# Will this change to a Trainium2 kernel pass its check?

The kernel runs 3 model parts in a row (bertl, mixerl, mpt1b) on the 8 cores of one Trainium2 chip. It is written with Tile and Bass and kept as a source tree under src/, which a build step joins into one file. The check builds it, runs it in the instruction-level simulator with the race detector on, and compares the outputs with a reference. The source before the change passes.

## The change

~~~diff
--- a/src/bertl/attention.py
+++ b/src/bertl/attention.py
@@ -11,21 +11,20 @@
     s.dve.wait(k.free[7])
 def project(k):
     flips = lambda tiles, dve: chain(*(inproj.flip_tile(k, j, dve) for j in tiles))
-    run(flips(range(3), True))
+    run(flips(range(4), True))
     columns(k)
     run(inproj.queries_keys(k, 0, 0, dve=True))
-    run(flips((3, 4), True))
+    run(flips((4, 5), True))
     run(inproj.queries_keys(k, 0, 320, dve=True))
     other = scores.both(k, 0, ((0, 4), (4, 1)))
-    weave(flips((5, 6, 7), False), other)
+    weave(flips((6, 7, 8, 9), False), other)
+    scores.rows(k) if k.rows_due else None
     weave(inproj.queries_keys(k, 1, 0), other)
-    weave(flips((8, 9), False), other)
     run(other)
     scores.rows(k)
-    last = inproj.queries_keys(k, 1, 320)
-    run(last, 3)
-    scores.rows(k)
-    run(last)
+    run(inproj.queries_keys(k, 1, 320))
+    while k.rows_due:
+        scores.rows(k)
     other = scores.both(k, 1, ((0, 1), (1, 4)))
     weave(inproj.values(k, 0), other)
     scores.rows(k)
--- a/src/bertl/loads.py
+++ b/src/bertl/loads.py
@@ -8,13 +8,12 @@
     k.stream.load(k.a[vecs], loads, queue)
 def head(k):
     a, ins, load, act = k.a, k.ins, k.stream.load, k.nc.scalar
+    vectors(k, "vecs0", VECS, act)
     for j in range(2 * BLOCK):
         load(a[f"x{j}"], [(a[f"x{j}"][:], ins["bertl_x"][j * 128 : (j + 1) * 128, :])], act if j == 1 else None)
         if j in (1, 2, 4):
             n = {1: "q", 2: "k", 4: "v"}[j]
             load(a["w" + n], [(a["w" + n][:], ins["bertl_w_" + n][:, :].rearrange("(p k) m -> p k m", k=8))], act)
-        if j == 3:
-            vectors(k, "vecs0", VECS, act)
     load(a["bv"], [(a["bv"][:], ins["bertl_b_v"][:].unsqueeze(0).broadcast_to([128, 128]))], act)
 def own_rows(k):
     a = k.a
--- a/src/bertl/plan.py
+++ b/src/bertl/plan.py
@@ -5,9 +5,9 @@
     "wo": (34816, (128, 8, 1024), BF, 0, 1),
     "hi": (34816, (96, 1024), BF, 2, 3),
     "lo": (36864, (96, 1024), BF, 2, 3),
-    "hidB": (38912, (128, 4, 4, 128), BF, 3, 4),
+    "hidB": (38912, (128, 4, 4, 128), BF, 3, 3),
     "wu": (51200, (128, 8, 512), BF, 0, 3),
-    "wd": (59392, (128, 4, 1024), BF, 0, 4),
+    "wd": (59392, (128, 4, 1024), BF, 0, 3),
     "recvA": (86016, (128, 8, 96), BF, 0, 1),
     "recvB": (87552, (128, 8, 64), BF, 0, 1),
     "y0B": (86016, (64, 1024), BF, 4, 5),
--- a/src/mixerl/plan.py
+++ b/src/mixerl/plan.py
@@ -13,8 +13,8 @@
     "h": (187904, (96, 1024), BF, 3, 3),
     "h1": (189952, (128, 4, 128), BF, 3, 3),
     "o2": (190976, (128, 6, 128), BF, 3, 3),
-    "n1": (196096, (96, 1024), BF, 3, 4),
-    "n1T": (203264, (128, 2, 8, 48), BF, 3, 4),
+    "n1": (196096, (96, 1024), BF, 3, 3),
+    "n1T": (206848, (128, 2, 8, 48), BF, 3, 4),
     "alln0": (88576, (128, 8, 8, 48), BF, 3, 4),
     "alln1": (94720, (128, 8, 8, 48), BF, 3, 4),
     "mhid0": (109056, (128, 4, 3, 128), BF, 4, 4),
--- a/src/mpt1b/plan.py
+++ b/src/mpt1b/plan.py
@@ -7,12 +7,13 @@
     "pn": (117248, (96, 1024), BF, 5, 5),
     "pnT": (119296, (128, 8, 32), BF, 5, 5),
 }
-for _i in range(4):
-    PLAN[f"pwd{_i}"] = (34816 + 8192 * _i, (128, 8, 512), BF, 5, 5)
+for _i, _at in enumerate((187904, 196096, 51200, 59392)):
+    PLAN[f"pwd{_i}"] = (_at, (128, 8, 512), BF, 4, 5)
 for _i in range(2):
     PLAN[f"pwu{_i}"] = (150016 + 16384 * _i, (128, 16, 512), BF, 2, 5)
 for _i in range(8):
     PLAN[f"prp{_i}"] = (100864 + 1024 * _i, (128, 512), BF, 5, 5)
     PLAN[f"ppart{_i}"] = (109056 + 1024 * _i, (128, 512), BF, 5, 5)
-    PLAN[f"y2_{_i}"] = (67584 + 1024 * _i, (16, 512), BF, 5, 5)
+for _i in range(2):
+    PLAN[f"y2_{_i}"] = (67584 + 4096 * _i, (16, 2048), BF, 5, 5)
 
--- a/src/mpt1b/rows.py
+++ b/src/mpt1b/rows.py
@@ -47,7 +47,7 @@
         full = s.pe.mark(nc.tensor.matmul(bank, lhsT=a["s16"][:], rhs=a[f"prp{i}"][:], start=False, stop=True))
         line = s.dve if i % 2 else s.act
         line.wait(full)
-        e = line.mark((nc.vector.tensor_copy if i % 2 else nc.scalar.copy)(out=a[f"y2_{i}"][:], in_=bank))
+        e = line.mark((nc.vector.tensor_copy if i % 2 else nc.scalar.copy)(out=a[f"y2_{g}"][:, 512 * n : 512 * n + 512], in_=bank))
         s.ends(full, a["ident"], a["y1"], a["s16"], a[f"prp{i}"])
-        s.ends(e, a[f"y2_{i}"], a.pairs[2 + i % 4 // 2])
+        s.ends(e, a[f"y2_{g}"], a.pairs[2 + i % 4 // 2])
 
--- a/src/schedule.py
+++ b/src/schedule.py
@@ -21,8 +21,7 @@
     k = Ctx(tc, ins, outs)
     k.a = Arena(tc.nc, plan_of([plan.PLAN, bertl_plan.PLAN, mixerl_plan.PLAN, mpt1b_plan.PLAN]))
     k.sems, k.stream = Sems(tc), stream.Stream(k)
-    k.every = [tc.nc.dram_tensor(f"every{i}", list(o.shape), BF) for i, o in enumerate(outs[:2])]
-    k.pieces = [tc.nc.dram_tensor(f"piece{i}", [128, 512], BF) for i in range(len(PIECES))]
+    k.every = [tc.nc.dram_tensor(f"every{i}", list(o.shape), BF) for i, o in enumerate(outs)]
     with tc.manual_schedule():
         tc.nc.scalar.preload_act_table_set("natural_log_exp_and_others")
         bertl_loads.head(k)
@@ -74,23 +73,21 @@
         rows.norm_b(k)
         for m in range(4):
             up(k, "wu", "allxA0", "hidA0", m, "bertl")
-            if m == 2:
-                k.stream.use(stream.HEAD)
-                k.stream.gate()
-                mpt1b_loads.up(k)
         rows.flip_b(k)
         link.gather(a["allxB"][:], a["x1TB"][:], "R p k t -> S p R k t")
         rows.keep(k, "A")
-        for j in range(3):
-            mlp.down(k, a["wd"], a["hidA0"], j, a[f"part{j}"])
+        up(k, "wu", "allxA1", "hidA1", 0, "bertl")
+        k.stream.use(stream.HEAD)
+        k.stream.gate()
+        mpt1b_loads.up(k)
+        for j in range(6):
+            mlp.down(k, a["wd"], a[f"hidA{j // 3}"], j % 3, a[f"part{j}"])
             send_part(k, link, f"rp{j}", f"part{j}")
-        for m in range(4):
-            up(k, "wu", "allxA1", "hidA1", m, "bertl")
-        for j in range(3, 6):
-            mlp.down(k, a["wd"], a["hidA1"], j - 3, a[f"part{j}"])
-            send_part(k, link, f"rp{j}", f"part{j}")
-        rows.keep(k, "B")
-        up(k, "wu", "allxB", "hidB", 0, "bertl")
+            if j < 3:
+                up(k, "wu", "allxA1", "hidA1", j + 1, "bertl")
+            if j == 4:
+                rows.keep(k, "B")
+                up(k, "wu", "allxB", "hidB", 0, "bertl")
         rows.add_up(k, "A", [0, 1, 2, 3, 4], residual=True)
         up(k, "wu", "allxB", "hidB", 1, "bertl")
         rows.add_up(k, "A", [5])
@@ -99,14 +96,16 @@
         link.scatter(a["ht"][:], a["h"][:], "R (j q) (S c) -> S (R q) j c", S=8, q=16)
         for m in range(2, 4):
             up(k, "wu", "allxB", "hidB", m, "bertl")
+        warm(k, 4, 0)
         for j in (6, 7):
             mlp.down(k, a["wd"], a["hidB"], j - 6, a[f"part{j}"])
-        warm(k, 18, 0)
+        warm(k, 14, 0)
         tokens.up(k)
         tokens.down(k)
         link.scatter(a["ot"][:], a["o2"][:], "R (S q) j c -> S (j q) (R c)", S=8, q=16)
         mlp.down(k, a["wd"], a["hidB"], 2, a["part8"])
-        warm(k, 18, 0)
+        mlp.down(k, a["wd"], a["hidB"], 3, a["part9"])
+        warm(k, 12, 0)
         channels.norm(k)
 def third_link(k):
     a = k.a
@@ -116,44 +115,44 @@
         for c in range(2):
             link.gather(a[f"alln{c}"][:], a["n1T"][:, c], "R p k t -> S p R k t", hold=True)
         channels.keep(k)
-        mlp.down(k, a["wd"], a["hidB"], 3, a["part9"])
-        warm(k, 10, 0)
+        warm(k, 16, 0)
         for j in range(6, 10):
             send_part(k, link, f"rp{j}", f"part{j}")
         rows_out(k, link, 0, 0, 6, a["y0A"][:])
         folds = iter(range(16))
-        for c in range(2):
-            for m in range(4):
-                up(k, "cwu", f"alln{c}", f"mhid{c}", m, "mixerl")
+        for m in range(4):
+            up(k, "cwu", "alln0", "mhid0", m, "mixerl")
+            mpt1b_rows.fold(k, next(folds))
+            if m == 1:
+                k.stream.gate()
+                mpt1b_loads.down(k)
+        up(k, "cwu", "alln1", "mhid1", 0, "mixerl")
+        for j in range(6):
+            mlp.down(k, a["cwd"], a[f"mhid{j // 3}"], j % 3, a[f"mpart{j}"])
+            send_part(k, link, f"mrp{j}", f"mpart{j}")
+            for _ in range(2):
                 mpt1b_rows.fold(k, next(folds))
-                if (c, m) == (0, 3):
-                    k.stream.gate()
-                    mpt1b_loads.down(k)
-            for j in range(3 * c, 3 * c + 3):
-                mlp.down(k, a["cwd"], a[f"mhid{c}"], j % 3, a[f"mpart{j}"])
-                send_part(k, link, f"mrp{j}", f"mpart{j}")
-                if j < 4:
-                    for _ in range(2):
-                        mpt1b_rows.fold(k, next(folds))
-                if j == 3:
-                    rows.add_up(k, "B", [6, 7, 8, 9])
-                if j == 4:
-                    channels.begin(k, 0, [0, 1, 2])
+            if j < 3:
+                up(k, "cwu", "alln1", "mhid1", j + 1, "mixerl")
+            if j == 3:
+                rows.add_up(k, "B", [6, 7, 8, 9])
+            if j == 4:
+                channels.begin(k, 0, [0, 1, 2])
         channels.finish(k, 0, [3], lambda made: mpt1b_rows.norm(k, made))
         rows.second_norm(k, "B")
 def fourth_link(k):
     a = k.a
-    every = [k.every[0][768:1280, :], k.every[1][:, :], *(p[:, :] for p in k.pieces)]
+    every = [k.every[0][768:1280, :], k.every[1][:, :], k.every[2][:, :]]
     with Link(k, "mpt", 19, [a[n][:] for n in ("palln", *(f"prp{i}" for i in range(8)))] + every) as link:
         mpt1b_rows.flip(k)
         link.gather(a["palln"][:], a["pnT"][:], "R p k t -> S p R k t", hold=True)
-        channels.finish(k, 1, [4, 5])
-        warm(k, 10, 0)
-        rows_out(k, link, 0, 6, 10, a["y0B"][:])
-        rows_out(k, link, 1, 0, 6, a["y1"][:])
+        warm(k, 16, 0)
         for m in range(8):
             mlp.up(k, a[f"pwu{m // 4}"], a["palln"], a["phid"], m, None, 0, wm=m % 4)
             if m == 1:
+                channels.finish(k, 1, [4, 5])
+                rows_out(k, link, 0, 6, 10, a["y0B"][:])
+                rows_out(k, link, 1, 0, 6, a["y1"][:])
                 k.stream.gate()
                 copy_out(k, 0, range(10))
                 copy_out(k, 1, range(6))
@@ -164,14 +163,18 @@
                 finish_piece(k, link, i - LAG)
         for i in range(len(PIECES) - LAG, len(PIECES)):
             finish_piece(k, link, i)
+def y2_rows(k, g, cols):
+    return (t[128 * g : 128 * g + 128, cols].rearrange("(j r q) c -> j r q c", r=8, q=8) for t in (k.every[2], k.outs[2]))
 def finish_piece(k, link, i):
     g, n = PIECES[i]
     mpt1b_rows.finish(k, i)
-    out = k.outs[2][128 * g : 128 * g + 128, 512 * n : 512 * n + 512]
-    dst, out = (t.rearrange("(j r q) c -> j r q c", r=8, q=8) for t in (k.pieces[i][:, :], out))
-    home.send(k, link, lambda r: dst[:, r], k.a[f"y2_{i}"][:])
-    with k.tc.If(k.pid == 0):
-        for j in range(2):
-            k.nc.sync.dma_start(out=out[j, 0], in_=k.a[f"y2_{i}"][8 * j : 8 * j + 8, :])
-            k.nc.sync.dma_start(out=out[j, 1:], in_=dst[j, 1:])
+    dst, _ = y2_rows(k, g, slice(512 * n, 512 * n + 512))
+    home.send(k, link, lambda r: dst[:, r], k.a[f"y2_{g}"][:, 512 * n : 512 * n + 512])
+    if n >= 2:
+        cols = slice(0, 1536) if n == 2 else slice(1536, 2048)
+        src, out = y2_rows(k, g, cols)
+        with k.tc.If(k.pid == 0):
+            for j in range(2):
+                k.nc.sync.dma_start(out=out[j, 0], in_=k.a[f"y2_{g}"][8 * j : 8 * j + 8, cols])
+                k.nc.sync.dma_start(out=out[j, 1:], in_=src[j, 1:])
 
~~~

## Review

The diff moves flip_tile and queries_keys in project(k) of src/bertl/attention.py and calls scores.rows under k.rows_due. Which lines of src/ define or use flip_tile, queries_keys, rows_due, both and k.free, so that the wait chain around the new order can be followed?

~~~text
$ grep -rnE 'flip_tile|queries_keys|rows_due|def both|def rows|k\.free|def weave|def run|xT|def values' src
src/bertl/inproj.py:3:def flip_tile(k, j, dve=True):
src/bertl/inproj.py:5:    x, out = a[f"x{j}"], a[f"xT{j // 5}"]
src/bertl/inproj.py:11:        s.pe.wait(k.free[i])
src/bertl/inproj.py:19:            k.free[i] = s.dve.mark(nc.vector.tensor_copy(out=dst, in_=src))
src/bertl/inproj.py:22:            k.free[i] = s.act.mark(nc.scalar.copy(out=dst, in_=src))
src/bertl/inproj.py:23:        k.xt_ready[j].append(k.free[i])
src/bertl/inproj.py:28:def queries_keys(k, b, c0, dve=False):
src/bertl/inproj.py:34:        s.pe.wait(k.free[i], *(m for j in range(5 if c0 else 3) for m in k.xt_ready[5 * b + j]))
src/bertl/inproj.py:36:            mm = nc.tensor.matmul(bank, lhsT=a[w][:, n, :], rhs=a[f"xT{b}"][:, n, c0 : c0 + 320], start=n == 0, stop=n == 7)
src/bertl/inproj.py:50:        k.free[i] = [k.qk_ready[b, 0], k.qk_ready[b, 1]]
src/bertl/inproj.py:52:def values(k, b):
src/bertl/inproj.py:57:        s.pe.wait(k.free[i], *(m for j in range(5) for m in k.xt_ready[5 * b + j]))
src/bertl/inproj.py:60:                lhsT = a[f"xT{b}"][:, f, (t0 + t) * 128 : (t0 + t + 1) * 128]
src/bertl/inproj.py:68:        k.free[i] = s.dve.mark(nc.vector.tensor_tensor(out=dst, in0=src, in1=bias, op=ALU.add))
src/bertl/inproj.py:69:        k.v_ready[b] = k.free[i]
src/bertl/probs.py:13:    s.pe.wait(k.free[2 * i], *(k.row_ready[5 * b + t] for t in range(t0, t0 + n)))
src/bertl/probs.py:18:    k.free[2 * i] = k.free[2 * i + 1] = e
src/bertl/probs.py:24:    s.pe.wait(e, k.free[bank], k.free[bank + 1], k.v_ready[b])
src/bertl/probs.py:44:        k.free[bank + h] = k.rec_free = s.dve.mark(nc.vector.tensor_tensor(out=out[hp], in0=i0, in1=i1, op=ALU.mult))
src/bertl/rows.py:40:    k.free[2 * pair] = k.free[2 * pair + 1] = m
src/bertl/plan.py:17:    "xT0": (129536, (128, 8, 640), BF, 0, 0),
src/bertl/plan.py:18:    "xT1": (139776, (128, 8, 640), BF, 0, 0),
src/bertl/attention.py:9:    k.free[7] = s.dve.mark(nc.vector.tensor_copy(out=a["cols0"][:], in_=out))
src/bertl/attention.py:10:    s.act.wait(k.free[7])
src/bertl/attention.py:11:    s.dve.wait(k.free[7])
src/bertl/attention.py:13:    flips = lambda tiles, dve: chain(*(inproj.flip_tile(k, j, dve) for j in tiles))
src/bertl/attention.py:16:    run(inproj.queries_keys(k, 0, 0, dve=True))
src/bertl/attention.py:18:    run(inproj.queries_keys(k, 0, 320, dve=True))
src/bertl/attention.py:21:    weave(inproj.queries_keys(k, 1, 0), other)
src/bertl/attention.py:25:    last = inproj.queries_keys(k, 1, 320)
src/bertl/attention.py:44:        names += ["xT0", "xT1", "ident", "wq", "wk", "wv", "vecs0", "cols0", "q0", "q1", "k0", "k1", "v", "bv", "nm", "part", "ls", "rec"]
src/bertl/scores.py:10:            s.pe.wait(k.free[6 + h], k.qk_ready[b, h])
src/bertl/scores.py:21:            k.free[6 + h] = s.dve.mark(nc.vector.tensor_reduce(out=out, in_=src, axis=AX.X, op=ALU.max))
src/bertl/scores.py:23:    s.dve.wait(k.free[6], k.free[7])
src/bertl/scores.py:26:    k.rows_due.append((b, i0, n, neg))
src/bertl/scores.py:27:def rows(k, bank=None):
src/bertl/scores.py:29:    b, i0, n, neg = k.rows_due.pop(0)
src/bertl/scores.py:31:    s.pe.wait(k.free[i], neg)
src/bertl/scores.py:38:    k.free[i] = line.mark(copy(out=a["q1"][0:1, cols], in_=a.bank(i)[0:1, : n * 128]))
src/bertl/scores.py:40:        k.row_ready[t] = k.free[i]
(49 lines in all)
~~~

The result gave queries_keys at src/bertl/inproj.py:28 and its waits on k.free and k.xt_ready at line 34. What banks do flip_tile and queries_keys take, which engines evacuate them, and what does line 50 store in k.free?

~~~text
$ cat -n src/bertl/inproj.py | sed -n '1,72p'
1	from src.bertl.config import COL
2	from src.common.ctx import ACT, ALU
3	def flip_tile(k, j, dve=True):
4	    nc, a, s = k.nc, k.a, k.s
5	    x, out = a[f"x{j}"], a[f"xT{j // 5}"]
6	    c = slice(j % 5 * 128, (j % 5 + 1) * 128)
7	    k.xt_ready[j] = []
8	    for half in range(2):
9	        i = 2 * (j % 2) + half
10	        bank = a.bank(i)
11	        s.pe.wait(k.free[i])
12	        for n in range(4):
13	            f = 4 * half + n
14	            mm = nc.tensor.matmul(bank[:, n * 128 : (n + 1) * 128], lhsT=x[:, f::8], rhs=a["ident"][:], start=True, stop=True)
15	        full = s.pe.mark(mm)
16	        src, dst = bank.rearrange("p (n t) -> p n t", n=4), out[:, 4 * half : 4 * half + 4, c]
17	        if half and dve:
18	            s.dve.wait(full)
19	            k.free[i] = s.dve.mark(nc.vector.tensor_copy(out=dst, in_=src))
20	        else:
21	            s.act.wait(full)
22	            k.free[i] = s.act.mark(nc.scalar.copy(out=dst, in_=src))
23	        k.xt_ready[j].append(k.free[i])
24	        yield
25	def turn(k):
26	    k.turns += 1
27	    return 4 + k.turns % 2
28	def queries_keys(k, b, c0, dve=False):
29	    nc, a, s = k.nc, k.a, k.s
30	    cols = slice(b * 640 + c0, b * 640 + c0 + 320)
31	    for w, bias, out in (("wq", "b_q", "q"), ("wk", "b_k", "k")):
32	        i = turn(k)
33	        bank = a.bank(i)[:, :320]
34	        s.pe.wait(k.free[i], *(m for j in range(5 if c0 else 3) for m in k.xt_ready[5 * b + j]))
35	        for n in range(8):
36	            mm = nc.tensor.matmul(bank, lhsT=a[w][:, n, :], rhs=a[f"xT{b}"][:, n, c0 : c0 + 320], start=n == 0, stop=n == 7)
37	            if n in (2, 5):
38	                yield
39	        full = s.pe.mark(mm)
40	        for h in range(2):
41	            hp = slice(64 * h, 64 * h + 64)
42	            col = a["cols0"][hp, COL[bias] : COL[bias] + 1]
43	            line = s.dve if h and dve else s.act
44	            line.wait(full)
45	            if h and dve:
46	                inst = nc.vector.tensor_scalar(out=a[out + "1"][hp, cols], in0=bank[hp], scalar1=col, scalar2=None, op0=ALU.add)
47	            else:
48	                inst = nc.scalar.activation(out=a[f"{out}{h}"][hp, cols], in_=bank[hp], func=ACT.Identity, bias=col)
49	            k.qk_ready[b, h] = line.mark(inst)
50	        k.free[i] = [k.qk_ready[b, 0], k.qk_ready[b, 1]]
51	        yield
52	def values(k, b):
53	    nc, a, s = k.nc, k.a, k.s
54	    for t0, n in ((0, 4), (4, 1)):
55	        i = turn(k)
56	        bank = a.bank(i)
57	        s.pe.wait(k.free[i], *(m for j in range(5) for m in k.xt_ready[5 * b + j]))
58	        for t in range(n):
59	            for f in range(8):
60	                lhsT = a[f"xT{b}"][:, f, (t0 + t) * 128 : (t0 + t + 1) * 128]
61	                mm = nc.tensor.matmul(bank[:, t * 128 : (t + 1) * 128], lhsT=lhsT, rhs=a["wv"][:, f, :], start=f == 0, stop=f == 7)
62	            if t < n - 1:
63	                yield
64	        s.dve.wait(s.pe.mark(mm))
65	        src = bank[:, : n * 128].rearrange("p (t h e) -> p t h e", t=n, h=2)
66	        bias = a["bv"][:].rearrange("p (h e) -> p h e", h=2).unsqueeze(1).broadcast_to([128, n, 2, 64])
67	        dst = a["v"][:, 5 * b + t0 : 5 * b + t0 + n, :].rearrange("p t (x e) -> p t x e", x=4)[:, :, 0:4:3, :]
68	        k.free[i] = s.dve.mark(nc.vector.tensor_tensor(out=dst, in0=src, in1=bias, op=ALU.add))
69	        k.v_ready[b] = k.free[i]
70	        yield
~~~

The grep also pointed to src/bertl/scores.py:10-40, where rows pops k.rows_due. When does both append to rows_due, and which bank and region does rows write, given that the changed project places its calls anew?

~~~text
$ cat -n src/bertl/scores.py | sed -n '1,42p'
1	from src.bertl.inproj import turn
2	from src.common.ctx import ALU, AX
3	def maxima(k, b, i0, n):
4	    nc, a, s = k.nc, k.a, k.s
5	    tiles = slice(5 * b + i0, 5 * b + i0 + n)
6	    keys = b * 640
7	    for i in range(n + 1):
8	        for h in range(2):
9	            bank = a.bank(6 + h)
10	            s.pe.wait(k.free[6 + h], k.qk_ready[b, h])
11	            for t in range(n) if i == n else (i,):
12	                lhsT = a[f"q{h}"][:, (5 * b + i0 + t) * 128 : (5 * b + i0 + t + 1) * 128]
13	                kh = a[f"k{h}"]
14	                out, rhs = (bank, kh[:, keys : keys + 512]) if i < n else (bank[:, t * 128 : (t + 1) * 128], kh[:, keys + 512 : keys + 640])
15	                mm = nc.tensor.matmul(out, lhsT=lhsT, rhs=rhs, start=True, stop=True)
16	            s.dve.wait(s.pe.mark(mm))
17	            if i < n:
18	                out, src = a["part"][:, 5 * b + i0 + i, 1 - h, 0:1], bank
19	            else:
20	                out, src = a["part"][:, tiles, 1 - h, 1], bank[:, : n * 128].rearrange("p (t r) -> p t r", t=n)
21	            k.free[6 + h] = s.dve.mark(nc.vector.tensor_reduce(out=out, in_=src, axis=AX.X, op=ALU.max))
22	            yield
23	    s.dve.wait(k.free[6], k.free[7])
24	    dst = a["nm"][:, tiles, :].rearrange("p t (h z) -> p t h z", h=2)[:, :, :, 0]
25	    neg = s.dve.mark(nc.vector.tensor_reduce(out=dst, in_=a["part"][:, tiles], axis=AX.X, op=ALU.max, negate=True))
26	    k.rows_due.append((b, i0, n, neg))
27	def rows(k, bank=None):
28	    nc, a, s = k.nc, k.a, k.s
29	    b, i0, n, neg = k.rows_due.pop(0)
30	    i = bank or turn(k)
31	    s.pe.wait(k.free[i], neg)
32	    for t in range(n):
33	        mm = nc.tensor.matmul(a.bank(i)[:, t * 128 : (t + 1) * 128], lhsT=a["nm"][:, 5 * b + i0 + t, :], rhs=a["ident"][:], start=True, stop=True)
34	    line, copy = (s.dve, nc.vector.tensor_copy) if bank else (s.act, nc.scalar.copy)
35	    line.wait(s.pe.mark(mm))
36	    cols = slice((5 * b + i0) * 128, (5 * b + i0 + n) * 128)
37	    copy(out=a["q0"][64:65, cols], in_=a.bank(i)[64:65, : n * 128])
38	    k.free[i] = line.mark(copy(out=a["q1"][0:1, cols], in_=a.bank(i)[0:1, : n * 128]))
39	    for t in range(5 * b + i0, 5 * b + i0 + n):
40	        k.row_ready[t] = k.free[i]
41	def both(k, b, parts):
42	    for i0, n in parts:
~~~

The lines showed that flip_tile uses banks 0 to 3, queries_keys banks 4 and 5 by turn, maxima banks 6 and 7; maxima appends to rows_due at src/bertl/scores.py:26 at the end of each part, and rows writes q0[64:65] and q1[0:1], partitions that queries_keys does not write. The diff's first hunk is in project. What follows project, and does each part's rows precede its readers and the close of its tiles?

~~~text
$ cat -n src/bertl/attention.py | sed -n '1,58p'
1	from itertools import chain
2	from src.bertl import inproj, probs, scores
3	from src.common.order import run, weave
4	from src.common.section import Section
5	def columns(k):
6	    nc, a, s = k.nc, k.a, k.s
7	    out = a.bank(7)[:, :22]
8	    s.dve.wait(s.pe.mark(nc.tensor.matmul(out, lhsT=a["vecs0"][:], rhs=a["ident"][:22, :22], start=True, stop=True)))
9	    k.free[7] = s.dve.mark(nc.vector.tensor_copy(out=a["cols0"][:], in_=out))
10	    s.act.wait(k.free[7])
11	    s.dve.wait(k.free[7])
12	def project(k):
13	    flips = lambda tiles, dve: chain(*(inproj.flip_tile(k, j, dve) for j in tiles))
14	    run(flips(range(3), True))
15	    columns(k)
16	    run(inproj.queries_keys(k, 0, 0, dve=True))
17	    run(flips((3, 4), True))
18	    run(inproj.queries_keys(k, 0, 320, dve=True))
19	    other = scores.both(k, 0, ((0, 4), (4, 1)))
20	    weave(flips((5, 6, 7), False), other)
21	    weave(inproj.queries_keys(k, 1, 0), other)
22	    weave(flips((8, 9), False), other)
23	    run(other)
24	    scores.rows(k)
25	    last = inproj.queries_keys(k, 1, 320)
26	    run(last, 3)
27	    scores.rows(k)
28	    run(last)
29	    other = scores.both(k, 1, ((0, 1), (1, 4)))
30	    weave(inproj.values(k, 0), other)
31	    scores.rows(k)
32	    weave(inproj.values(k, 1), other, 2)
33	    run(other)
34	def attention(k):
35	    a = k.a
36	    with Section(k, "attention") as s:
37	        project(k)
38	        steps = probs.pipeline(k)
39	        while next(steps) < 2:
40	            pass
41	        s.ends(s.dve.last(), a["mixA"])
42	        run(steps)
43	        names = [f"x{j}" for j in range(10)] + [f"p{i}" for i in range(4)]
44	        names += ["xT0", "xT1", "ident", "wq", "wk", "wv", "vecs0", "cols0", "q0", "q1", "k0", "k1", "v", "bv", "nm", "part", "ls", "rec"]
45	        for line in (s.pe, s.act, s.dve):
46	            s.ends(line.last(), *(a[n] for n in names), *a.pairs)
47	        s.ends(s.dve.last(), a["mixB"])
~~~

The diff alters the bodies of several links, the dram tensors and the order of gates in src/schedule.py. How are links opened and closed, what does send_part do, and in which order do the phases, loads and plan steps run in the old file?

~~~text
$ cat -n src/schedule.py | sed -n '1,80p'
1	from src.bertl import rows
2	from src.bertl.attention import attention
3	from src.bertl import config as bertl
4	from src.bertl import loads as bertl_loads
5	from src.bertl import plan as bertl_plan
6	from src.common import consts, home, mlp, plan, stream
7	from src.common.arena import Arena, plan_of
8	from src.common.ctx import BF, Ctx
9	from src.common.exchange import Link
10	from src.common.section import Sems
11	from src.common.warm import warm
12	from src.mixerl import channels, tokens
13	from src.mixerl import config as mixerl
14	from src.mixerl import loads as mixerl_loads
15	from src.mixerl import plan as mixerl_plan
16	from src.mpt1b import loads as mpt1b_loads
17	from src.mpt1b import plan as mpt1b_plan
18	from src.mpt1b import rows as mpt1b_rows
19	from src.mpt1b.config import LAG, PIECES
20	def run(tc, ins, outs):
21	    k = Ctx(tc, ins, outs)
22	    k.a = Arena(tc.nc, plan_of([plan.PLAN, bertl_plan.PLAN, mixerl_plan.PLAN, mpt1b_plan.PLAN]))
23	    k.sems, k.stream = Sems(tc), stream.Stream(k)
24	    k.every = [tc.nc.dram_tensor(f"every{i}", list(o.shape), BF) for i, o in enumerate(outs[:2])]
25	    k.pieces = [tc.nc.dram_tensor(f"piece{i}", [128, 512], BF) for i in range(len(PIECES))]
26	    with tc.manual_schedule():
27	        tc.nc.scalar.preload_act_table_set("natural_log_exp_and_others")
28	        bertl_loads.head(k)
29	        consts.matrices(k)
30	        k.pid = tc.nc.sync.partition_id()
31	        bertl_loads.own_rows(k)
32	        k.stream.use(stream.BODY)
33	        bertl_loads.rest(k)
34	        bertl_loads.vectors(k, "vecs1", mixerl.VECS)
35	        mixerl_loads.weights(k)
36	        first_link(k)
37	        second_link(k)
38	        third_link(k)
39	        fourth_link(k)
40	def up(k, w, x, hid, m, layer):
41	    cols, col = ("cols0", bertl.COL["b_up"]) if layer == "bertl" else ("cols1", mixerl.COL["b_c0up"])
42	    mlp.up(k, k.a[w], k.a[x], k.a[hid], m, k.a[cols], col)
43	def send_part(k, link, dst, src):
44	    link.scatter(k.a[dst][:], k.a[src][:], "R (S q) n -> S (R q) n", S=8)
45	def rows_out(k, link, i, first, last, src):
46	    dst, out = (t[128 * first : 128 * last, :].rearrange("(j r q) c -> j r q c", r=8, q=16) for t in (k.every[i], k.outs[i]))
47	    home.send(k, link, lambda r: dst[:, r], src)
48	    with k.tc.If(k.pid == 0):
49	        for j in range(last - first):
50	            k.nc.sync.dma_start(out=out[j, 0], in_=src[16 * j : 16 * j + 16, :])
51	def copy_out(k, i, tiles):
52	    with k.tc.If(k.pid == 0):
53	        for j in tiles:
54	            rows_ = slice(128 * j + 16, 128 * j + 128)
55	            k.nc.sync.dma_start(out=k.outs[i][rows_, :], in_=k.every[i][rows_, :])
56	def first_link(k):
57	    a = k.a
58	    with Link(k, "attention", 4, [a[n][:] for n in ("recvA", "recvB", "allxA0", "allxA1")]) as link:
59	        rows.residual(k)
60	        rows.biases(k)
61	        attention(k)
62	        link.scatter(a["recvA"][:], a["mixA"][:], "R p S t -> S p R t")
63	        k.nc.scalar.preload_act_table_set("gelu_apprx_tanh_and_others")
64	        link.scatter(a["recvB"][:], a["mixB"][:], "R p S t -> S p R t")
65	        warm(k, 8, 0)
66	        rows.first(k)
67	        consts.columns(k, "vecs1", "cols1", 0)
68	        warm(k, 24, 0)
69	        for c in range(2):
70	            link.gather(a[f"allxA{c}"][:], a["x1TA"][:, c], "R p k t -> S p R k t", hold=c == 0)
71	def second_link(k):
72	    a = k.a
73	    with Link(k, "tokens", 9, [a["allxB"][:], *(a[f"rp{j}"][:] for j in range(6)), a["ht"][:], a["ot"][:]]) as link:
74	        rows.norm_b(k)
75	        for m in range(4):
76	            up(k, "wu", "allxA0", "hidA0", m, "bertl")
77	            if m == 2:
78	                k.stream.use(stream.HEAD)
79	                k.stream.gate()
80	                mpt1b_loads.up(k)
~~~

In the plan files the diff moves n1T, pwd0, pwd1 and the y2 tiles, begins pwd0 to pwd3 in phase 4, and ends n1, hidB and wd in phase 3 at their old addresses. Which byte ranges and phases does every entry of the plans hold, so that tiles sharing bytes in phases 2 to 5 can be found?

~~~text
$ grep -rnE ': \([0-9]+, \(|PLAN\[|for _i|PLAN = ' src
src/mpt1b/plan.py:2:PLAN = {
src/mpt1b/plan.py:3:    "palln": (127488, (128, 8, 8, 32), BF, 4, 5),
src/mpt1b/plan.py:4:    "fold0": (137728, (128, 512), F32, 4, 4),
src/mpt1b/plan.py:5:    "fold1": (139776, (128, 512), F32, 4, 4),
src/mpt1b/plan.py:6:    "phid": (96768, (128, 8, 2, 128), BF, 5, 5),
src/mpt1b/plan.py:7:    "pn": (117248, (96, 1024), BF, 5, 5),
src/mpt1b/plan.py:8:    "pnT": (119296, (128, 8, 32), BF, 5, 5),
src/mpt1b/plan.py:10:for _i in range(4):
src/mpt1b/plan.py:11:    PLAN[f"pwd{_i}"] = (34816 + 8192 * _i, (128, 8, 512), BF, 5, 5)
src/mpt1b/plan.py:12:for _i in range(2):
src/mpt1b/plan.py:13:    PLAN[f"pwu{_i}"] = (150016 + 16384 * _i, (128, 16, 512), BF, 2, 5)
src/mpt1b/plan.py:14:for _i in range(8):
src/mpt1b/plan.py:15:    PLAN[f"prp{_i}"] = (100864 + 1024 * _i, (128, 512), BF, 5, 5)
src/mpt1b/plan.py:16:    PLAN[f"ppart{_i}"] = (109056 + 1024 * _i, (128, 512), BF, 5, 5)
src/mpt1b/plan.py:17:    PLAN[f"y2_{_i}"] = (67584 + 1024 * _i, (16, 512), BF, 5, 5)
src/bertl/plan.py:2:PLAN = {
src/bertl/plan.py:3:    "part": (4384, (128, 10, 2, 2), F32, 0, 1),
src/bertl/plan.py:4:    "bv": (4544, (128, 128), BF, 0, 0),
src/bertl/plan.py:5:    "wo": (34816, (128, 8, 1024), BF, 0, 1),
src/bertl/plan.py:6:    "hi": (34816, (96, 1024), BF, 2, 3),
src/bertl/plan.py:7:    "lo": (36864, (96, 1024), BF, 2, 3),
src/bertl/plan.py:8:    "hidB": (38912, (128, 4, 4, 128), BF, 3, 4),
src/bertl/plan.py:9:    "wu": (51200, (128, 8, 512), BF, 0, 3),
src/bertl/plan.py:10:    "wd": (59392, (128, 4, 1024), BF, 0, 4),
src/bertl/plan.py:11:    "recvA": (86016, (128, 8, 96), BF, 0, 1),
src/bertl/plan.py:12:    "recvB": (87552, (128, 8, 64), BF, 0, 1),
src/bertl/plan.py:13:    "y0B": (86016, (64, 1024), BF, 4, 5),
src/bertl/plan.py:14:    "allxA0": (88576, (128, 8, 8, 48), BF, 0, 2),
src/bertl/plan.py:15:    "allxA1": (94720, (128, 8, 8, 48), BF, 0, 2),
src/bertl/plan.py:16:    "allxB": (100864, (128, 8, 8, 64), BF, 1, 3),
src/bertl/plan.py:17:    "xT0": (129536, (128, 8, 640), BF, 0, 0),
src/bertl/plan.py:18:    "xT1": (139776, (128, 8, 640), BF, 0, 0),
src/bertl/plan.py:19:    "s": (133632, (128, 1024), F32, 1, 2),
src/bertl/plan.py:20:    "t": (137728, (128, 1024), F32, 1, 3),
src/bertl/plan.py:21:    "s2": (141824, (128, 1024), F32, 1, 4),
src/bertl/plan.py:22:    "x1TA": (145920, (128, 2, 8, 48), BF, 1, 1),
src/bertl/plan.py:23:    "t2": (145920, (128, 1024), F32, 2, 4),
src/bertl/plan.py:24:    "wq": (150016, (128, 8, 128), BF, 0, 0),
src/bertl/plan.py:25:    "wk": (152064, (128, 8, 128), BF, 0, 0),
src/bertl/plan.py:26:    "wv": (154112, (128, 8, 128), BF, 0, 0),
(105 lines in all)
~~~

The plans show wu (0 to 3) and wd (now 0 to 3) at 51200 and 59392, where pwd2 and pwd3 (4 to 5) will lie, but the output stopped before src/mixerl/plan.py; project pops rows_due only after both parts of batch 0 are run, and old order of links was printed to line 80. What lies at 187904 to 208384, where pwd0, pwd1 and n1T go?

~~~text
$ cat -n src/mixerl/plan.py | sed -n '1,60p'
1	from src.common.ctx import BF, F32
2	PLAN = {
3	    "wtu": (6144, (128, 6, 512), BF, 0, 4),
4	    "wtd": (12288, (128, 4, 768), BF, 0, 4),
5	    "cwu": (18432, (128, 8, 512), BF, 0, 4),
6	    "cwd": (26624, (128, 4, 1024), BF, 0, 4),
7	    "r_gt": (79872, (96, 1024), BF, 0, 4),
8	    "r_bt": (81920, (96, 1024), BF, 0, 4),
9	    "r_bcd": (83968, (96, 1024), BF, 0, 4),
10	    "ht": (4544, (128, 6, 128), BF, 1, 3),
11	    "ot": (194048, (96, 1024), BF, 1, 3),
12	    "x1m": (183808, (96, 1024), F32, 3, 4),
13	    "h": (187904, (96, 1024), BF, 3, 3),
14	    "h1": (189952, (128, 4, 128), BF, 3, 3),
15	    "o2": (190976, (128, 6, 128), BF, 3, 3),
16	    "n1": (196096, (96, 1024), BF, 3, 4),
17	    "n1T": (203264, (128, 2, 8, 48), BF, 3, 4),
18	    "alln0": (88576, (128, 8, 8, 48), BF, 3, 4),
19	    "alln1": (94720, (128, 8, 8, 48), BF, 3, 4),
20	    "mhid0": (109056, (128, 4, 3, 128), BF, 4, 4),
21	    "mhid1": (112128, (128, 4, 3, 128), BF, 4, 4),
22	    "y1": (204800, (96, 1024), BF, 4, 5),
23	}
24	for _j, _at in enumerate((67584, 69632, 71680, 77824, 133632, 135680)):
25	    PLAN[f"mpart{_j}"] = (115200 + 2048 * _j, (128, 1024), BF, 4, 4)
26	    PLAN[f"mrp{_j}"] = (_at, (128, 1024), BF, 3, 4)
~~~

The same result left src/common unprinted, though src/schedule.py lines 6 to 11 import plan, arena and stream from it. Which entries of src/common/plan.py hold space in the phases and bytes that the change uses?

~~~text
$ grep -rnE . src/common/plan.py
1:from src.common.ctx import BF, F32
2:PLAN = {
3:    "ident": (0, (128, 128), BF, 0, 5),
4:    "ones": (256, (128, 128), BF, 0, 5),
5:    "selA": (1024, (128, 6, 96), BF, 0, 5),
6:    "selB": (2176, (128, 4, 64), BF, 0, 5),
7:    "s16": (2688, (128, 16), BF, 0, 5),
8:    "vecs0": (2816, (22, 128), BF, 0, 0),
9:    "vecs1": (3072, (46, 128), BF, 0, 2),
10:    "cols0": (3328, (128, 22), F32, 0, 3),
11:    "cols1": (3424, (128, 46), F32, 0, 5),
12:}
13:for _i in range(8):
14:    PLAN[f"ln{_i}"] = (3616 + 96 * _i, (128, 24), F32, 0, 5)
~~~

The diff opens pwd loads earlier with stream.gate, and loads vecs0 first on the scalar queue. How does src/common/stream.py, imported at src/schedule.py line 6, count loads, limit queues and wait at gate?

~~~text
$ cat -n src/common/stream.py | sed -n '1,80p'
1	HEAD, BODY = 12, 4
2	class Stream:
3	    def __init__(self, k):
4	        self.k, self.n, self.ring = k, 0, None
5	        self.rings = {n: [k.tc.alloc_semaphore(f"load{n}_{i}") for i in range(n)] for n in (HEAD, BODY)}
6	        self.turns = {HEAD: 0, BODY: 0}
7	        self.gate_sem, self.gates = k.tc.alloc_semaphore("gate"), 0
8	        self.use(HEAD)
9	    def use(self, ring):
10	        self.ring = ring
11	    def gate(self):
12	        k = self.k
13	        with k.tc.tile_critical(name="gate", done={}):
14	            k.nc.tensor.nop().then_inc(self.gate_sem, 1)
15	            self.gates += 1
16	            k.nc.sync.wait_ge(self.gate_sem, self.gates)
17	    def load(self, tensor, parts, queue=None):
18	        k, ring = self.k, self.rings[self.ring]
19	        sem = ring[self.turns[self.ring] % len(ring)]
20	        self.turns[self.ring] += 1
21	        self.n += 1
22	        with k.tc.tile_critical(name=f"load{self.n}", done={(sem, 16 * len(parts)): [tensor[:]]}):
23	            for out, src in parts:
24	                (queue or k.nc.sync).dma_start(out=out, in_=src).then_inc(sem, 16)
25	    def weight(self, tensor, src, c0=0):
26	        k, ring = self.k, self.rings[self.ring]
27	        kt, m = tensor.shape[1], tensor.shape[2]
28	        rows = src[:, c0 : c0 + m].rearrange("(k p) m -> p k m", p=128)
29	        step, at, counts = max(1, 1024 // m), self.turns[self.ring], [0] * len(ring)
30	        self.n += 1
31	        done = {}
32	        with k.tc.tile_critical(name=f"load{self.n}", done=done):
33	            for n, i in enumerate(range(0, kt, step)):
34	                r = (at + n) % len(ring)
35	                if counts[r]:
36	                    k.nc.sync.wait_ge(ring[r], counts[r])
37	                k.nc.sync.dma_start(out=tensor[:, i : i + step, :], in_=rows[:, i : i + step, :]).then_inc(ring[r], 16)
38	                counts[r] += 16
39	            done.update({(ring[r], c): [tensor[:]] for r, c in enumerate(counts) if c})
40	        self.turns[self.ring] = at + n + 1
41	    def row(self, tensor, src):
42	        self.load(tensor, [(tensor[:], src[:].unsqueeze(0).broadcast_to(list(tensor.shape)))])
~~~

n1 (196096, now ending in phase 3) lies under pwd1 (196096 to 204288), h, h1, o2 and ot under pwd0; the HEAD ring has 12 semaphores and gate makes sync wait for PE. Which lines of src/ read n1, n1T, ot, hidB and pwd, which tiles lie from 196096 upwards, and who defines phases?

~~~text
$ grep -rnE '"n1"|"n1T"|"ot"|"hi"|"lo"|pwd|(19[6-9]|20[0-9])[0-9]{3}|phase|"t2"|"hidB"|def (keep|norm|fold|begin|finish|down|send)\(|part\{_j|hidA' src
src/mpt1b/rows.py:6:def norm(k, made):
src/mpt1b/rows.py:30:def fold(k, i):
src/mpt1b/rows.py:40:def finish(k, i):
src/mpt1b/plan.py:11:    PLAN[f"pwd{_i}"] = (34816 + 8192 * _i, (128, 8, 512), BF, 5, 5)
src/mpt1b/loads.py:1:def down(k):
src/mpt1b/loads.py:3:        k.stream.weight(k.a[f"pwd{i}"], k.ins["mpt1b_w_down"], 512 * i)
src/bertl/rows.py:6:S = {"A": ("s", "t", 0, 3), "B": ("s2", "t2", 1, 2)}
src/bertl/rows.py:70:def keep(k, g):
src/bertl/rows.py:80:            hi = s.act.mark(k.nc.scalar.copy(out=a["hi"][:], in_=x))
src/bertl/rows.py:82:            m = s.dve.mark(k.nc.vector.tensor_tensor(out=a["lo"][:], in0=x, in1=a["hi"][:], op=ALU.subtract))
src/bertl/rows.py:83:            s.ends(m, a["hi"], a["lo"])
src/bertl/rows.py:89:    first = [] if g == "B" else [(a["ident"][:rows, :rows], "hi"), (a["ident"][:rows, :rows], "lo")]
src/bertl/rows.py:95:                start = src == ("hi" if g == "A" else f"rp{tiles[0]}")
src/bertl/plan.py:6:    "hi": (34816, (96, 1024), BF, 2, 3),
src/bertl/plan.py:7:    "lo": (36864, (96, 1024), BF, 2, 3),
src/bertl/plan.py:8:    "hidB": (38912, (128, 4, 4, 128), BF, 3, 4),
src/bertl/plan.py:23:    "t2": (145920, (128, 1024), F32, 2, 4),
src/bertl/plan.py:40:    "nrmA": (196096, (96, 1024), BF, 1, 1),
src/bertl/plan.py:41:    "r_bab": (198144, (96, 1024), F32, 0, 2),
src/bertl/plan.py:42:    "x1TB": (202240, (128, 8, 64), BF, 2, 2),
src/bertl/plan.py:43:    "hidA0": (203264, (128, 4, 3, 128), BF, 2, 2),
src/bertl/plan.py:44:    "hidA1": (206336, (128, 4, 3, 128), BF, 2, 2),
src/bertl/plan.py:45:    "y0A": (209408, (96, 1024), BF, 2, 4),
src/bertl/plan.py:56:    PLAN[f"part{_j}"] = (109056 + 2048 * _j, (128, 1024), BF, 2, 3)
src/schedule.py:73:    with Link(k, "tokens", 9, [a["allxB"][:], *(a[f"rp{j}"][:] for j in range(6)), a["ht"][:], a["ot"][:]]) as link:
src/schedule.py:76:            up(k, "wu", "allxA0", "hidA0", m, "bertl")
src/schedule.py:85:            mlp.down(k, a["wd"], a["hidA0"], j, a[f"part{j}"])
src/schedule.py:88:            up(k, "wu", "allxA1", "hidA1", m, "bertl")
src/schedule.py:90:            mlp.down(k, a["wd"], a["hidA1"], j - 3, a[f"part{j}"])
src/schedule.py:93:        up(k, "wu", "allxB", "hidB", 0, "bertl")
src/schedule.py:95:        up(k, "wu", "allxB", "hidB", 1, "bertl")
src/schedule.py:101:            up(k, "wu", "allxB", "hidB", m, "bertl")
src/schedule.py:103:            mlp.down(k, a["wd"], a["hidB"], j - 6, a[f"part{j}"])
src/schedule.py:107:        link.scatter(a["ot"][:], a["o2"][:], "R (S q) j c -> S (j q) (R c)", S=8, q=16)
src/schedule.py:108:        mlp.down(k, a["wd"], a["hidB"], 2, a["part8"])
src/schedule.py:117:            link.gather(a[f"alln{c}"][:], a["n1T"][:, c], "R p k t -> S p R k t", hold=True)
src/schedule.py:119:        mlp.down(k, a["wd"], a["hidB"], 3, a["part9"])
src/schedule.py:161:            mlp.down(k, a[f"pwd{n}"], a["phid"], g, a[f"ppart{i}"])
src/common/arena.py:25:            assert last < first2 or last2 < first, f"{name} [{lo}, {hi}) and {name2} [{lo2}, {hi2}) share bytes in one phase"
src/common/home.py:5:def send(k, link, dst, src):
(58 lines in all)
~~~

The plan lines give each tile two phase numbers, while stream.py shows loads naming their tensors in tile_critical; the assert of src/common/arena.py:25, printed by the last grep, compares these numbers for tiles that share bytes. How does Arena, imported at src/schedule.py line 7, turn them into tiles, order a new tile after an old one on its bytes, and bound the top address?

~~~text
$ cat -n src/common/arena.py | sed -n '1,80p'
1	from src.common.ctx import BF, F32
2	BASE = 16512
3	SIZE = 212800
4	BYTES = {BF: 2, F32: 4}
5	def plan_of(layers):
6	    plan = {}
7	    for rows in layers:
8	        for name, row in rows.items():
9	            assert name not in plan, name
10	            plan[name] = row
11	    return plan
12	def check(plan):
13	    spans = []
14	    for name, (off, shape, dt, first, last) in plan.items():
15	        size = BYTES[dt]
16	        for n in shape[1:]:
17	            size *= n
18	        assert off % 32 == 0 and off + size <= SIZE, (name, off, size)
19	        spans.append((off, off + size, first, last, name))
20	    spans.sort()
21	    for i, (lo, hi, first, last, name) in enumerate(spans):
22	        for lo2, hi2, first2, last2, name2 in spans[i + 1 :]:
23	            if lo2 >= hi:
24	                break
25	            assert last < first2 or last2 < first, f"{name} [{lo}, {hi}) and {name2} [{lo2}, {hi2}) share bytes in one phase"
26	class Arena:
27	    def __init__(self, nc, plan):
28	        check(plan)
29	        self.nc, self.plan, self.placed = nc, plan, {}
30	        self.pairs = [nc.alloc_psum_tensor(f"pair{i}", [128, 2, 512], F32) for i in range(4)]
31	    def __getitem__(self, name):
32	        if name not in self.placed:
33	            off, shape, dt, _, _ = self.plan[name]
34	            self.placed[name] = self.nc.alloc_sbuf_tensor_at(name, list(shape), dt, offset=BASE + off)
35	        return self.placed[name]
36	    def bank(self, i):
37	        return self.pairs[i // 2][:, i % 2, :]
~~~

Arena checks overlaps by the declared phases alone; n1T ends at 208384, below y0A, and hidA1 ends in phase 2, but those checks cannot see a late reader, and mixerl uses were cut off. In src/mixerl/channels.py, called at src/schedule.py, do norm, keep, begin or finish read n1 or other tiles that pwd0 and pwd1 now overwrite, and on which engine?

~~~text
$ cat -n src/mixerl/channels.py | sed -n '1,80p'
1	from src.common import norms
2	from src.common.ctx import ALU
3	from src.common.flip import flip_rows
4	from src.common.section import Section
5	from src.mixerl.config import COL, EPS
6	PARTS = ((range(0, 4), slice(0, 64), 2), (range(4, 6), slice(64, 96), 2))
7	def norm(k):
8	    nc, a = k.nc, k.a
9	    ln = a["ln5"]
10	    with Section(k, "channel_norm") as s:
11	        marks = []
12	        for n in range(2):
13	            c = slice(n * 512, (n + 1) * 512)
14	            m = s.dve.mark(nc.vector.tensor_tensor(out=a["x1m"][:, c], in0=a["ot"][:, c], in1=a["y0A"][:, c], op=ALU.add))
15	            marks.append(norms.half_stats(k, ln, n, a["x1m"][:, c], m))
16	        mean, r, m = norms.rstd(k, ln, 96, EPS, *marks)
17	        for n in range(2):
18	            c = slice(n * 512, (n + 1) * 512)
19	            m = norms.center(k, s.dve, a["n1"][:, c], a["x1m"][:, c], mean, r, m)
20	        s.ends(m, a["x1m"], a["ot"], a["y0A"], ln, a["n1"])
21	def flip(k):
22	    a = k.a
23	    with Section(k, "flip_c") as s:
24	        marks = flip_rows(k, a["n1"][:], 96, 3, lambda f: a["n1T"][:, :, f, :], a["cols1"], COL["g_c0"], COL["b_c0"])
25	        for m in marks:
26	            s.ends(m, a["n1T"], a.pairs[3], a["cols1"])
27	        s.ends(s.pe.last(), a["n1"], a["ident"])
28	def keep(k):
29	    a = k.a
30	    with Section(k, "keep_m") as s:
31	        m = s.dve.mark(k.nc.vector.tensor_tensor(out=a["x1m"][:], in0=a["x1m"][:], in1=a["r_bcd"][:], op=ALU.add))
32	        s.ends(m, a["x1m"], a["r_bcd"])
33	def add_up(k, part, tiles):
34	    nc, a, s = k.nc, k.a, k.s
35	    every, rows, pair = PARTS[part]
36	    marks = []
37	    for n in range(2):
38	        for j in tiles:
39	            bank, rhs = a.pairs[pair][rows, n, :], a[f"mrp{j}"][:, n * 512 : (n + 1) * 512]
40	            mm = nc.tensor.matmul(bank, lhsT=a["selA"][:, j, rows], rhs=rhs, start=j == every[0], stop=j == every[-1])
41	        marks.append(s.pe.mark(mm))
42	    s.ends(marks[1], a["selA"], *(a[f"mrp{j}"] for j in tiles))
43	    return marks
44	def begin(k, part, tiles):
45	    with Section(k, f"begin_m{part}") as s:
46	        s.ends(add_up(k, part, tiles)[1], k.a.pairs[PARTS[part][2]])
47	def finish(k, part, tiles, then=None):
48	    nc, a = k.nc, k.a
49	    _, rows, pair = PARTS[part]
50	    with Section(k, f"finish_m{part}") as s:
51	        made, marks = add_up(k, part, tiles), []
52	        for n in range(2):
53	            c = slice(n * 512, (n + 1) * 512)
54	            s.dve.wait(made[n])
55	            m = s.dve.mark(nc.vector.tensor_tensor(out=a["y1"][rows, c], in0=a.pairs[pair][rows, n, :], in1=a["x1m"][rows, c], op=ALU.add))
56	            marks.append(m)
57	        s.ends(m, a["x1m"], a.pairs[pair])
58	        s.ends(then(marks) if then else m, a["y1"])
~~~

channels.py showed that n1's last reader is the PE flip (lines 24 to 27), and that keep reads only x1m and r_bcd, so n1 under pwd1 is released before the gate. Open points are home.send, mpt1b fold and Link, whose bodies were not read. Does the check of the changed kernel pass?

## Verdict

1. Project: banks 4 and 5 go by turn (inproj.py 25-34), and maxima uses 6 and 7 without turn. xt_ready holds each needed tile before queries_keys. For batch 0 rows pops after run(other); for batch 1 its call in project stands before the second run(other). It waits on neg and writes q0[64:65] and q1[0:1], apart from the projected partitions. Closed.
2. Loads: vecs0 shifts the HEAD ring (stream.py 17-24). x8 now reuses its semaphore, while columns stands after flips 0 to 3 and reads vecs0 and ident. How Tile clears a reused semaphore was not read; likely harmless.
3. Bytes: pwd1 (196096 to 204288) covers n1. norm writes n1 from x1m on DVE, flip reads it on PE (channels.py 14-27), and keep does not read it. The gate only makes sync wait until PE reaches its nop; the load's section names pwd1, so Tile makes it wait for earlier work on the same bytes. n1T ends at 208384, below y0A at 209408; hidA1 ends in phase 2. pwd2 and pwd3 follow the PE reads of wu and wd in the same way; part9, now in the second link, stood before the gate in the old order too. Closed, except that release of h, o2 and x1TB after their sends rests on the unread Link.
4. y2: two tiles of 4096 bytes fill the same 8192 bytes. The joined output copy follows home.send of the same columns; home.send was not read. Open, likely ordered as before.
5. PSUM: begin leaves pair 2 accumulating (channels.py 6, 44-46), and folds now also stand between begin and finish. fold was not read; its F32 tiles suggest no PSUM. This risk weighs most and stays open, likely harmless. Likely result: passes.

Forecast: passes.

## The check

~~~text
tile_stack_bertl_mixerl_mpt1b.py: 33 modules, 1229 lines
Relative error of output 0 in the simulator: 3.111e-03
Relative error of output 1 in the simulator: 4.528e-03
Relative error of output 2 in the simulator: 5.296e-03
1 passed
~~~

## What the pass rests on

The check passed, with relative errors from 3.111e-03 to 5.296e-03, but that does not show what ordered the moved calls. In project the loop over k.rows_due now stands after the whole of queries_keys(k, 1, 320), where the old rows call stood after three of its steps, and src/bertl/scores.py:31 gives PE the mark neg. Does the run fail on nm when neg is dropped there?

The wait on neg at src/bertl/scores.py:31 makes PE wait for the DVE reduction that writes nm at line 25 before the matmul at line 33 reads nm. The changed project writes nm for part (4, 1) of batch 0 in run(other) and calls rows for it in the loop over k.rows_due. The remaining wait, k.free[i] for bank 4 or 5, names the last copy out of that bank by ACT or DVE and not the DVE reduction into nm. Without neg, PE may read nm while DVE still has it to write, which is a data race between PE and DVE on nm.

~~~diff
--- a/src/bertl/scores.py
+++ b/src/bertl/scores.py
@@ -28,7 +28,7 @@
     nc, a, s = k.nc, k.a, k.s
     b, i0, n, neg = k.rows_due.pop(0)
     i = bank or turn(k)
-    s.pe.wait(k.free[i], neg)
+    s.pe.wait(k.free[i])
     for t in range(n):
         mm = nc.tensor.matmul(a.bank(i)[:, t * 128 : (t + 1) * 128], lhsT=a["nm"][:, 5 * b + i0 + t, :], rhs=a["ident"][:], start=True, stop=True)
     line, copy = (s.dve, nc.vector.tensor_copy) if bank else (s.act, nc.scalar.copy)
~~~

The build succeeds and the simulator run fails with a RaceCondition between the PE matmul of src/bertl/scores.py:33 and the DVE reduction of line 25 on nm.

~~~text
tile_stack_bertl_mixerl_mpt1b.py: 33 modules, 1229 lines
E   concourse.bass_interp.WorkerRaceCondition: Worker process crashed during simulation: 1 (exit code 1), 2 (exit code 1), 3 (exit code 1), 4 (exit code 1), 5 (exit code 1), 6 (exit code 1), 7 (exit code 1), 8 (exit code 1)
E   Worker 1 raised bass_rust.RaceCondition: Single-core race (core 0)
E   READ(timed_kernel/nm_189) without proper synchronization with prior op WRITE(timed_kernel/nm_189) which is DVE instruction #41, but this READ is only synchronized with DVE instructions through #38.
E   Prior Instruction I-690 : DVE TensorReduce wait:S[dve_1]>=38 out=[dt.bfloat16@timed_kernel/nm_189_set+512:[[1280, 128], [64, 2]]] in=[dt.float32@timed_kernel/part_557_set+16:[[40, 128], [2, 2], [1, 2]]] op=AluOpType.max axis=AxisListType.X negate=True  update:S[dve_1]++1 layer=timed_kernel
E   Current Instruction I-727 :  PE Matmult wait:S[act_1]>=25 out=[dt.float32@pair2_set:[[1024, 128], [1, 128]]] in=[dt.bfloat16@timed_kernel/ident_178_set:[[128, 128], [1, 128]], dt.bfloat16@timed_kernel/nm_189_set+512:[[1280, 128], [1, 128]]] start_tensor_calc=True stop_tensor_calc=True tile_size=(128, 128) tile_position=(0, 0)  update:S[pe_1]++1 layer=timed_kernel
E   Prior WRITE AP: PhysicalAccessPattern(ap=[[1280, 128], [64, 2]], offset=512, dtype=dt.bfloat16, dynamic_ap_info=None, memref='timed_kernel/nm_189', memsetref='timed_kernel/nm_189_set', shape_register=None, bass_ap=None)
E   Current READ AP: PhysicalAccessPattern(ap=[[1280, 128], [1, 128]], offset=512, dtype=dt.bfloat16, dynamic_ap_info=None, memref='timed_kernel/nm_189', memsetref='timed_kernel/nm_189_set', shape_register=None, bass_ap=None)
E   Shadow view of prior WRITE:323
E   Shadow view of current READ:344
E   Prior Instruction Traceback:
E     File "test_sim_stack_bertl_mixerl_mpt1b.py", line 1161, in test_tile_stack_bertl_mixerl_mpt1b
E       _rtest()
E     File "test_sim_stack_bertl_mixerl_mpt1b.py", line 867, in test_tile_stack_bertl_mixerl_mpt1b
E       _ret = tile_stack_bertl_mixerl_mpt1b_kernel(tc, ins, outs)
E     File "src/main.py:6, in tile_stack_bertl_mixerl_mpt1b_kernel
E       schedule__run(tc, ins, outs)
E     File "src/schedule.py:35, in schedule__run
E       schedule__first_link(k)
E     File "src/schedule.py:60, in schedule__first_link
E       bertl_attention__attention(k)
E     File "src/bertl/attention.py:36, in bertl_attention__attention
E       bertl_attention__project(k)
E     File "src/bertl/attention.py:23, in bertl_attention__project
E       common_order__run(other)
E     File "src/common/order.py:4, in common_order__run
E       if next(steps, common_order___END) is common_order___END:
E     File "src/bertl/scores.py:43, in bertl_scores__both
E       yield from bertl_scores__maxima(k, b, i0, n)
E     File "src/bertl/scores.py:25, in bertl_scores__maxima
E       neg = s.dve.mark(nc.vector.tensor_reduce(out=dst, in_=a["part"][:, tiles], axis=common_ctx__AX.X, op=common_ctx__ALU.max, negate=True))
E   Current Instruction Traceback:
E     File "test_sim_stack_bertl_mixerl_mpt1b.py", line 1161, in test_tile_stack_bertl_mixerl_mpt1b
E       _rtest()
E     File "test_sim_stack_bertl_mixerl_mpt1b.py", line 867, in test_tile_stack_bertl_mixerl_mpt1b
E       _ret = tile_stack_bertl_mixerl_mpt1b_kernel(tc, ins, outs)
E     File "src/main.py:6, in tile_stack_bertl_mixerl_mpt1b_kernel
E       schedule__run(tc, ins, outs)
E     File "src/schedule.py:35, in schedule__run
E       schedule__first_link(k)
E     File "src/schedule.py:60, in schedule__first_link
...
E     File "src/bertl/scores.py:33, in bertl_scores__rows
E       mm = nc.tensor.matmul(a.bank(i)[:, t * 128 : (t + 1) * 128], lhsT=a["nm"][:, 5 * b + i0 + t, :], rhs=a["ident"][:], start=True, stop=True)
E   caused by RuntimeError: in instruction I-727: OpDebugInfo(OpDebugInfoData { op_name: None, tensorizer_id: None, filename: Some("tile_stack_bertl_mixerl_mpt1b.py"), lineno: Some(190), bass_funcname: Some("bertl_scores__rows"), kernel_name: Some("test_tile_stack_bertl_mixerl_mpt1b:timed_kernel"), 
E   (The other workers' errors are in this exception's `raised`, and on stderr.)
1 failed
~~~

## Why

The changed kernel passed, and the runs isolate one order in it, which the source before the change has too. In src/bertl/scores.py, rows makes PE wait for neg, the mark of the DVE reduction into nm at line 25, before the matmul at line 33 reads nm. With neg taken out of line 31, the run ended in a RaceCondition: the PE read at offset 512 of nm was synchronized with DVE through #38, while the write was #41, issued from run(other) at src/bertl/attention.py:23. The runs do not isolate the new places of pwd0, pwd1 and n1T, the gates, the joined y2 tiles, or the order of begin and fold.

To carry away: rows held with the wait on neg beside the wait for its bank, and in the changed kernel the bank wait alone left a read of nm in a race.

Read before the verdict: src/bertl/inproj.py:1-72, src/bertl/scores.py:1-42, src/bertl/attention.py:1-58, src/schedule.py:1-80, src/mixerl/plan.py:1-60, src/common/stream.py:1-80, src/common/arena.py:1-80, src/mixerl/channels.py:1-80.
